# Will this change to a Trainium2 kernel pass its check?

The kernel runs 3 model parts in a row (qwen306, citri, f5) on the 8 cores of one Trainium2 chip. It is written with Tile and Bass and kept as a source tree under src/, which a build step joins into one file. The check builds it, runs it in the instruction-level simulator with the race detector on, and compares the outputs with a reference. The source before the change passes.

## The change

~~~diff
--- a/src/f5/config.py
+++ b/src/f5/config.py
@@ -4,6 +4,7 @@
 HID, HT = 2048, 16
 EPS = 1e-6
 SCALE = 0.125
+LATE = 6
 WARM = {"square": 6, "power": 4, "norm": 8, "gather": 32, "step": 2, "mix": 26}
 SHIFT_A, SCALE_A, GATE_A, SHIFT_M, SCALE_M, GATE_M = range(6)
 def source(i):
--- a/src/f5/mlp.py
+++ b/src/f5/mlp.py
@@ -2,7 +2,7 @@
 from src.common.mm import blocks, chain, cols, turn_blocks
 from src.common.order import Section
 from src.common.warm import warm
-from src.f5.config import GATE_A, GATE_M, HT, KT, SHIFT_M, WARM
+from src.f5.config import GATE_A, GATE_M, HT, KT, LATE, SHIFT_M, WARM
 from src.f5.norm import modulated
 ALU, ACT = mybir.AluOpType, mybir.ActivationFunctionType
 def mlp(k):
@@ -46,25 +46,22 @@
         s.pe.need(*gelu)
         downs = [k.stream.use(s, f"fdown{j}") for j in range(4)]
         s.dve.need(xb)
-        turned = []
-        def rows_out(half):
-            s.pe.need(turned[half])
-            rows = ar.bank16(half)[0:64, 0:512]
-            s.act.need(s.pe(turn_blocks(s, rows, [f["y2T"][:, 4 * half + i, :] for i in range(4)])))
-            m = s.act(nc.scalar.copy(f[f"y2n{half}"][:], rows))
-            s.ends_at(m, f[f"y2n{half}"], f["y2T"], ar.psum[0])
+        done = []
         for i in range(KT):
             pairs = [(cols(blocks(downs[kk // 4][0].t, 4)[:, kk % 4, :], i), f["hid"][:, kk, :]) for kk in range(HT)]
-            m = chain(s, tile(ar.bank(6 + i // 4), i % 4), pairs, [downs[kk // 4][1] for kk in range(HT)])
-            if i == 5:
-                rows_out(0)
-            if i % 4 == 3:
+            m = chain(s, tile(ar.bank(6 + i // LATE), i % LATE), pairs, [downs[kk // 4][1] for kk in range(HT)])
+            if i + 1 in (LATE, KT):
                 last = s.pe(m)
-                s.dve.need(last)
-                for j in range(i - 3, i + 1):
-                    y = s.dve(nc.vector.scalar_tensor_tensor(out=f["y2T"][:, j, :], in0=tile(ar.bank(6 + j // 4), j % 4), scalar=gate(GATE_M, j), in1=f["xb"][:, j, :], op0=ALU.mult, op1=ALU.add))
-                turned.append(y)
-        rows_out(1)
+                done.append(last)
+        for part, (c0, c1) in enumerate(((0, LATE), (LATE, KT))):
+            s.dve.need(done[part])
+            for i in range(c0, c1):
+                y = s.dve(nc.vector.scalar_tensor_tensor(out=f["y2T"][:, i, :], in0=tile(ar.bank(6 + part), i - c0), scalar=gate(GATE_M, i), in1=f["xb"][:, i, :], op0=ALU.mult, op1=ALU.add))
+            s.pe.need(y)
+            rows = ar.bank16(part)[0:64, 0 : 128 * (c1 - c0)]
+            s.act.need(s.pe(turn_blocks(s, rows, [f["y2T"][:, i, :] for i in range(c0, c1)])))
+            m = s.act(nc.scalar.copy(f[f"y2n{part}"][:], rows))
+            s.ends_at(m, f[f"y2n{part}"], f["y2T"], ar.psum[0])
         for j in range(4):
             k.stream.free(s, f"fup{j}", up)
             k.stream.free(s, f"fdown{j}", last)
--- a/src/f5/output.py
+++ b/src/f5/output.py
@@ -1,8 +1,8 @@
+from src.f5.config import LATE
 def store(k):
     nc, f, out = k.nc, k.f, k.outs[2]
     with k.tc.If(nc.sync.partition_id() == 0):
-        for half in range(2):
-            cols = slice(512 * half, 512 * half + 512)
-            nc.sync.dma_start(out=out[0:64, cols], in_=f[f"y2n{half}"][:])
-            nc.sync.dma_start(out=out[64:512, cols].rearrange("(r t) d -> t r d", t=64), in_=f[f"y2all{half}"][:, 1:8])
+        for part, (c0, c1) in enumerate(((0, 128 * LATE), (128 * LATE, 1024))):
+            nc.sync.dma_start(out=out[0:64, c0:c1], in_=f[f"y2n{part}"][:])
+            nc.sync.dma_start(out=out[64:512, c0:c1].rearrange("(r t) d -> t r d", t=64), in_=f[f"y2all{part}"][:, 1:8])
 
--- a/src/f5/plan.py
+++ b/src/f5/plan.py
@@ -1,4 +1,5 @@
 from src.common.arena import BF16, F32, P
+from src.f5.config import LATE
 KEPT = {
     "turn": (5504, [P, P], BF16),
     "cosT": (6144, [P, 512], BF16),
@@ -38,8 +39,10 @@
     "hid": (67840, [P, 16, 64], BF16),
     "y2T": (69888, [P, 8, 64], BF16),
     "x16": (71168, [P, 8, 64], BF16),
-    **{f"y2n{i}": (53376 + 1024 * i, [64, 512], BF16) for i in range(2)},
-    **{f"y2all{i}": (36864 + 8192 * i, [64, 8, 512], BF16) for i in range(2)},
+    "y2n0": (53376, [64, 128 * LATE], BF16),
+    "y2n1": (54912, [64, 1024 - 128 * LATE], BF16),
+    "y2all0": (36864, [64, 8, 128 * LATE], BF16),
+    "y2all1": (49152, [64, 8, 1024 - 128 * LATE], BF16),
 }
 def loads(ins):
     def cut(k, a=0, b=None):
~~~

## Review

The change splits y2T at column tile 6 instead of 4 and moves the turning after the chain loop. What does src/f5/mlp.py look like before the change, and which sections, banks and waits surround the down projection?

~~~text
$ cat -n src/f5/mlp.py | sed -n '1,80p'
1	from concourse import mybir
2	from src.common.mm import blocks, chain, cols, turn_blocks
3	from src.common.order import Section
4	from src.common.warm import warm
5	from src.f5.config import GATE_A, GATE_M, HT, KT, SHIFT_M, WARM
6	from src.f5.norm import modulated
7	ALU, ACT = mybir.AluOpType, mybir.ActivationFunctionType
8	def mlp(k):
9	    nc, f, c, ar = k.nc, k.f, k.consts, k.arena
10	    tile = lambda bank, i: cols(bank, i, 64)
11	    gate = lambda chunk, i: f["mod"][:, 8 * chunk + i : 8 * chunk + i + 1]
12	    with Section(k, "f5_mlp") as s:
13	        wo = [k.stream.use(s, f"fwo{j}") for j in range(2)]
14	        warm(k, s, WARM["mix"], 5)
15	        s.pe.need(*[x for _, x in wo])
16	        for i in range(KT):
17	            m = chain(s, tile(ar.bank(0), i), [(cols(blocks(wo[r // 4][0].t, 4)[:, r % 4, :], i), f["mA"][:, r, :]) for r in range(KT)])
18	        last = s.pe(m)
19	        s.sp.need(last)
20	        nc.scalar.preload_act_table(ACT.Gelu_apprx_tanh)
21	        s.dve.need(last)
22	        x16 = []
23	        for i in range(KT):
24	            x2 = s.dve(nc.vector.scalar_tensor_tensor(out=f["x2"][:, i, :], in0=tile(ar.bank(0), i), scalar=gate(GATE_A, i), in1=f["xb"][:, i, :], op0=ALU.mult, op1=ALU.add))
25	            if i % 2:
26	                s.act.need(x2)
27	                x16.append(s.act(nc.scalar.copy(f["x16"][:, i - 1 : i + 1, :], f["x2"][:, i - 1 : i + 1, :])))
28	        for j in range(2):
29	            k.stream.free(s, f"fwo{j}", last)
30	        s.ends_at(last, f["mA"])
31	        s.dve.need(x2)
32	        h = modulated(k, s, f["x2"][:], f["x16"], KT, x16, f["h2"], 1, SHIFT_M, 2)
33	        for i in range(KT):
34	            xb = s.dve(nc.vector.tensor_scalar(out=f["xb"][:, i, :], in0=f["x2"][:, i, :], scalar1=f["mb"][:, 8 + i : 9 + i], scalar2=None, op0=ALU.add))
35	        gelu = []
36	        for g in range(2):
37	            bank = ar.bank(4 + g)
38	            for i in range(8):
39	                item, loaded = k.stream.use(s, f"fup{2 * g + i // 4}")
40	                s.pe.need(loaded)
41	                chain(s, tile(bank, i), [(cols(blocks(item.t, KT)[:, kk, :], i % 4), f["h2"][:, kk, :]) for kk in range(KT)], h, more=True)
42	                m = nc.tensor.matmul(tile(bank, i), *c.bias_row("f5_b_up", 8 * g + i, 64), start=False, stop=True)
43	            up = s.pe(m)
44	            s.act.need(up)
45	            gelu.append(s.act(nc.scalar.activation(f["hid"][:, 8 * g : 8 * g + 8, :].rearrange("p k t -> p (k t)"), bank, ACT.Gelu_apprx_tanh)))
46	        s.pe.need(*gelu)
47	        downs = [k.stream.use(s, f"fdown{j}") for j in range(4)]
48	        s.dve.need(xb)
49	        turned = []
50	        def rows_out(half):
51	            s.pe.need(turned[half])
52	            rows = ar.bank16(half)[0:64, 0:512]
53	            s.act.need(s.pe(turn_blocks(s, rows, [f["y2T"][:, 4 * half + i, :] for i in range(4)])))
54	            m = s.act(nc.scalar.copy(f[f"y2n{half}"][:], rows))
55	            s.ends_at(m, f[f"y2n{half}"], f["y2T"], ar.psum[0])
56	        for i in range(KT):
57	            pairs = [(cols(blocks(downs[kk // 4][0].t, 4)[:, kk % 4, :], i), f["hid"][:, kk, :]) for kk in range(HT)]
58	            m = chain(s, tile(ar.bank(6 + i // 4), i % 4), pairs, [downs[kk // 4][1] for kk in range(HT)])
59	            if i == 5:
60	                rows_out(0)
61	            if i % 4 == 3:
62	                last = s.pe(m)
63	                s.dve.need(last)
64	                for j in range(i - 3, i + 1):
65	                    y = s.dve(nc.vector.scalar_tensor_tensor(out=f["y2T"][:, j, :], in0=tile(ar.bank(6 + j // 4), j % 4), scalar=gate(GATE_M, j), in1=f["xb"][:, j, :], op0=ALU.mult, op1=ALU.add))
66	                turned.append(y)
67	        rows_out(1)
68	        for j in range(4):
69	            k.stream.free(s, f"fup{j}", up)
70	            k.stream.free(s, f"fdown{j}", last)
71	        s.ends_at(y, f["x2"], f["xb"], f["mod"], f["mb"], f["mod1"], f["nrm"])
72	        s.ends_at(x16[-1], f["x16"])
73	        s.ends_at(up, f["h2"], c.rows[2])
74	        s.ends_at(last, f["hid"])
75	        s.ends_at(y, ar.psum[3], ar.psum[2], c.ident)
~~~

The change also moves y2n1 and y2all1 in src/f5/plan.py. Which offsets and shapes do the tiles of src/f5/plan.py have, and which of them lie in the byte ranges of the moved tiles?

~~~text
$ cat -n src/f5/plan.py | sed -n '1,80p'
1	from src.common.arena import BF16, F32, P
2	KEPT = {
3	    "turn": (5504, [P, P], BF16),
4	    "cosT": (6144, [P, 512], BF16),
5	    "sinT": (7168, [P, 512], BF16),
6	}
7	TABLE = {
8	    "cnat": (74240, [P, 2, 4, 32], BF16),
9	    "c32": (66048, [32, 2, 512], BF16),
10	    "spread": (68096, [32, P], BF16),
11	    "th": (58880, [P, 8], F32),
12	    "sc16": (58912, [P, 8], BF16),
13	    "modS": (58944, [P, 6], F32),
14	    "mod": (58976, [P, 48], F32),
15	    "mod1": (59168, [P, 16], F32),
16	    "mb": (59232, [P, 16], F32),
17	    "bk8": (59296, [P, 1], F32),
18	    "rs": (59328, [P, 1], F32),
19	    "xb": (0, [P, 8, 64], F32),
20	    "cen": (2048, [P, 8, 64], F32),
21	    "nrm": (4096, [P, 8, 64], F32),
22	    "sq": (6144, [P, 8, 64], BF16),
23	    "hS": (7168, [P, 8, 64], BF16),
24	    "hA": (8192, [P, 8, 8, 64], BF16),
25	    "qb": (16384, [P, 3, 512], BF16),
26	    "t1": (59392, [P, 2, 512], BF16),
27	    "t2": (61440, [P, 2, 512], BF16),
28	    "qkT": (63488, [P, 2, 512], BF16),
29	    "V": (65536, [P, 4, 128], BF16),
30	    "dg": (70912, [P, 64], F32),
31	    **{f"prob{i}": (20480 + 2048 * i, [P, 2, 512], BF16) for i in range(2)},
32	    "probT": (24576, [P, 2, 1024], BF16),
33	    "stat": (28672, [P, 32], F32),
34	    "mS": (28800, [P, 8, 64], BF16),
35	    "mA": (29824, [P, 8, 64], BF16),
36	    "x2": (30848, [P, 8, 64], F32),
37	    "h2": (66816, [P, 8, 64], BF16),
38	    "hid": (67840, [P, 16, 64], BF16),
39	    "y2T": (69888, [P, 8, 64], BF16),
40	    "x16": (71168, [P, 8, 64], BF16),
41	    **{f"y2n{i}": (53376 + 1024 * i, [64, 512], BF16) for i in range(2)},
42	    **{f"y2all{i}": (36864 + 8192 * i, [64, 8, 512], BF16) for i in range(2)},
43	}
44	def loads(ins):
45	    def cut(k, a=0, b=None):
46	        return lambda t: t[:].rearrange("p (k n) -> p k n", k=k)[:, :, a:b]
47	    def rows(w):
48	        return w.rearrange("(k p) n -> p k n", p=P)
49	    out = [(f"fmod{j}", 3072, [(cut(8), rows(ins["f5_w_mod"][:, 384 * j : 384 * (j + 1)]))]) for j in range(2)]
50	    out.append(("fqkv", 3072, [(cut(8, 128 * j, 128 * (j + 1)), rows(ins[f"f5_w_{n}"])) for j, n in enumerate("qkv")]))
51	    out += [(f"fwo{j}", 4096, [(cut(4), rows(ins["f5_w_o"][512 * j : 512 * (j + 1), :]))]) for j in range(2)]
52	    out += [(f"fup{j}", 4096, [(cut(8), rows(ins["f5_w_up"][:, 512 * j : 512 * (j + 1)]))]) for j in range(4)]
53	    out += [(f"fdown{j}", 4096, [(cut(4), rows(ins["f5_w_down"][512 * j : 512 * (j + 1), :]))]) for j in range(4)]
54	    return out
~~~

With the change y2n0 is at 53376 and y2n1 at 54912, y2all0 at 36864 and y2all1 at 49152, with other tiles of src/f5/plan.py below 36864 or from 58880 on. The change resizes y2n and y2all tiles and reuses bank16 views. Where in src/ are y2n, y2all, y2T, bank16 and the functions that use them named?

~~~text
$ grep -rnE 'y2n|y2all|y2T|bank16|turn_blocks|y2' src
src/citri/output.py:3:from src.common.mm import turn_blocks
src/citri/output.py:9:        s.act.need(s.pe(turn_blocks(s, ar.bank16(0), [t["y1T"][:, i, :] for i in range(CT)])))
src/citri/output.py:10:        m = s.act(nc.scalar.copy(t["y1all"][0:88, 0], ar.bank16(0)[0:88, 0:768]))
src/schedule.py:62:    halves = [(f[f"y2all{i}"][:], f[f"y2n{i}"][:]) for i in range(2)]
src/qwen306/mlp.py:3:from src.common.mm import blocks, chain, cols, turn_blocks
src/qwen306/mlp.py:102:            m = turn_blocks(s, cols(ar.bank16(0), kk), [q["y0T"][:, kk, :]])
src/qwen306/mlp.py:105:        out = s.act(nc.scalar.copy(q["y0n"][:], ar.bank16(0)))
src/qwen306/qkv.py:2:from src.common.mm import chain, cols, turn_blocks
src/qwen306/qkv.py:36:        bank = self.k.arena.bank16(TURN_X[i % 2])
src/qwen306/qkv.py:38:        self.pe_t[i] = s.pe(turn_blocks(s, bank, [q[f"xin{i}"][:, kk::8] for kk in range(KT)]))
src/qwen306/qkv.py:124:        bank = self.k.arena.bank16(TURN_HEADS)[:, 0:384]
src/qwen306/qkv.py:126:        self.pe_r[i] = s.pe(turn_blocks(s, bank, [cols(q["rop"][:, i % 2, :], h) for h in range(3)]))
src/qwen306/oproj.py:2:from src.common.mm import blocks, chain, cols, turn_blocks
src/qwen306/oproj.py:14:    turned = s.pe(turn_blocks(s, ar.bank16(4), [cols(q["xo"], kk) for kk in range(KT)]))
src/qwen306/oproj.py:17:    return s.act(nc.scalar.copy(q["xoT"][:].rearrange("p k n -> p (k n)"), ar.bank16(4)))
src/common/mm.py:11:def turn_blocks(s, bank, sources):
src/common/arena.py:28:    def bank16(self, i):
src/common/consts.py:55:        t = self.kit.arena.bank16(bank)[:, 0:n]
src/common/attend.py:29:            bank = self.k.arena.bank16(4 + b // 4)
src/common/attend.py:45:            dst, src = self.probT[:, t % 2, 256 * b : 256 * end], self.k.arena.bank16(4 + b // 4)[:, 0 : 256 * (end - b)]
src/f5/output.py:6:            nc.sync.dma_start(out=out[0:64, cols], in_=f[f"y2n{half}"][:])
src/f5/output.py:7:            nc.sync.dma_start(out=out[64:512, cols].rearrange("(r t) d -> t r d", t=64), in_=f[f"y2all{half}"][:, 1:8])
src/f5/mlp.py:2:from src.common.mm import blocks, chain, cols, turn_blocks
src/f5/mlp.py:52:            rows = ar.bank16(half)[0:64, 0:512]
src/f5/mlp.py:53:            s.act.need(s.pe(turn_blocks(s, rows, [f["y2T"][:, 4 * half + i, :] for i in range(4)])))
src/f5/mlp.py:54:            m = s.act(nc.scalar.copy(f[f"y2n{half}"][:], rows))
src/f5/mlp.py:55:            s.ends_at(m, f[f"y2n{half}"], f["y2T"], ar.psum[0])
src/f5/mlp.py:65:                    y = s.dve(nc.vector.scalar_tensor_tensor(out=f["y2T"][:, j, :], in0=tile(ar.bank(6 + j // 4), j % 4), scalar=gate(GATE_M, j), in1=f["xb"][:, j, :], op0=ALU.mult, op1=ALU.add))
src/f5/setup.py:2:from src.common.mm import blocks, chain, cols, turn_blocks
src/f5/setup.py:19:    s.dve.need(s.pe(turn_blocks(s, ar.bank16(7), [f["cnat"][:, j, i, :] for j in range(2) for i in range(4)])))
src/f5/setup.py:20:    m = s.dve(nc.vector.tensor_copy(f["c32"][:].rearrange("p j n -> p (j n)"), ar.bank16(7)[0:32, :]))
src/f5/plan.py:39:    "y2T": (69888, [P, 8, 64], BF16),
src/f5/plan.py:41:    **{f"y2n{i}": (53376 + 1024 * i, [64, 512], BF16) for i in range(2)},
src/f5/plan.py:42:    **{f"y2all{i}": (36864 + 8192 * i, [64, 8, 512], BF16) for i in range(2)},
src/f5/attention.py:3:from src.common.mm import blocks, chain, cols, turn_blocks
src/f5/attention.py:47:    turned = s.pe(turn_blocks(s, ar.bank16(5), [cols(f["qb"][:, 2, :], i) for i in range(QT)]))
src/f5/attention.py:49:    v = s.act(nc.scalar.copy(f["V"][:].rearrange("p i n -> p (i n)"), ar.bank16(5)[:, 0:512]))
~~~

The grep showed src/schedule.py line 62 and src/f5/output.py lines 6 and 7 as other users of both halves. The Section import in src/f5/mlp.py names src/common/order.py. How do Section, need, ends_at and the engine call record waits and releases, and does moving a need ahead of later instructions on the same engine change what those wait for?

~~~text
$ cat -n src/common/order.py | sed -n '1,45p'
1	from typing import NamedTuple
2	class Mark(NamedTuple):
3	    lane: object
4	    n: int
5	class Lane:
6	    def __init__(self, engine, sem):
7	        self.engine, self.sem, self.n, self.seen = engine, sem, 0, {}
8	    def __call__(self, inst):
9	        inst.then_inc(self.sem, 1)
10	        self.n += 1
11	        return Mark(self, self.n)
12	    def need(self, *marks):
13	        for m in marks:
14	            if m is not None and self.seen.get(m.lane, 0) < m.n:
15	                self.engine.wait_ge(m.lane.sem, m.n)
16	                self.seen[m.lane] = m.n
17	class Section:
18	    def __init__(self, kit, name):
19	        self.kit, self.name, nc = kit, name, kit.nc
20	        self.pe = Lane(nc.tensor, kit.sems["pe"])
21	        self.act = Lane(nc.scalar, kit.sems["act"])
22	        self.dve = Lane(nc.vector, kit.sems["dve"])
23	        self.pool = Lane(nc.gpsimd, kit.sems["pool"])
24	        self.sp = Lane(nc.sync, kit.sems["sp"])
25	        self.dmas, self.ends, self.done = {}, {}, {}
26	    def __enter__(self):
27	        self.guard = self.kit.tc.tile_critical(name=self.name, done=self.done)
28	        self.guard.__enter__()
29	        return self
30	    def dma(self, sem, out, in_, engine=None):
31	        lane = self.dmas.setdefault(id(sem), Lane(None, sem))
32	        (engine or self.kit.nc.sync).dma_start(out=out, in_=in_).then_inc(sem, 16)
33	        lane.n += 16
34	        return Mark(lane, lane.n)
35	    def ends_at(self, mark, *tensors):
36	        for t in tensors:
37	            self.ends[id(t)] = (t, mark)
38	    def __exit__(self, *exc):
39	        if exc[0] is None:
40	            for t, mark in self.ends.values():
41	                self.done.setdefault((mark.lane.sem, mark.n), []).append(t[:])
42	            for lane in (self.pe, self.act, self.dve, self.pool, self.sp, *self.dmas.values()):
43	                if lane.n:
44	                    self.done.setdefault((lane.sem, lane.n), [])
45	        return self.guard.__exit__(*exc)
~~~

Section shows that a need emits, for a mark its lane has not yet seen, a wait on the lane's engine at its place in order, and ends_at keeps the last mark per tensor. How does src/common/arena.py map bank and bank16 onto psum tiles, and how wide is one bank16 view against the 768 columns of the new first part?

~~~text
$ cat -n src/common/arena.py | sed -n '1,29p'
1	from concourse import mybir
2	BF16, F32 = mybir.dt.bfloat16, mybir.dt.float32
3	P = 128
4	RING = 126 * 1024
5	KEEP = RING
6	WORK = KEEP + 8192
7	TOTAL = 207 * 1024
8	class Arena:
9	    def __init__(self, nc, stack):
10	        self.nc = nc
11	        self.base = (nc.sbuf_base + 31) // 32 * 32
12	        stack.enter_context(nc.sbuf_tensor("arena", [P, TOTAL], mybir.dt.uint8))
13	        self.placed = {}
14	        self.warm = self.at("warm", [P, 512], BF16, KEEP + 4480)
15	        self.psum = [nc.alloc_psum_tensor(f"pair{i}", [P, 1024], F32) for i in range(4)]
16	    def at(self, name, shape, dtype, offset):
17	        size = 4 if dtype == F32 else 2
18	        for n in shape[1:]:
19	            size *= n
20	        assert offset + size <= TOTAL, (name, offset, size)
21	        t = self.nc.alloc_sbuf_tensor_at(name, list(shape), dtype, offset=self.base + offset)
22	        self.placed[name] = t
23	        return t
24	    def plan(self, table, prefix, base=WORK):
25	        return {n: self.at(f"{prefix}_{n}", shape, dtype, base + off) for n, (off, shape, dtype) in table.items()}
26	    def bank(self, i):
27	        return self.psum[i // 2][:, (i % 2) * 512 : (i % 2 + 1) * 512]
28	    def bank16(self, i):
29	        return self.bank(i).bitcast(BF16)
~~~

Arena shows psum pair 0 holding banks 0 and 1, pair 3 holding banks 6 and 7, and bank16 as a bitcast of 512 F32 columns, so 1024 BF16 columns hold 768. How do chain and turn_blocks in src/common/mm.py place their waits, start flags and sources?

~~~text
$ cat -n src/common/mm.py | sed -n '1,17p'
1	def chain(s, acc, pairs, ready=None, more=False):
2	    for i, (lhs, rhs) in enumerate(pairs):
3	        if ready:
4	            s.pe.need(ready[i])
5	        m = s.kit.nc.tensor.matmul(acc, lhs, rhs, start=i == 0, stop=not more and i == len(pairs) - 1)
6	    return m
7	def blocks(t, k):
8	    return t[:].rearrange("p (k n) -> p k n", k=k)
9	def cols(ap, i, n=128):
10	    return ap[:, n * i : n * i + n]
11	def turn_blocks(s, bank, sources):
12	    at = 0
13	    for x in sources:
14	        rows, width = x.shape[1], x.shape[0]
15	        m = s.kit.nc.tensor.transpose(bank[0:rows, at : at + width], x, s.kit.consts.ident[0:width, 0:width])
16	        at += width
17	    return m
~~~

The chain helper calls s.pe.need per pair when ready is given and sets start at pair zero, and turn_blocks writes 128 columns per source of y2T, so six sources fill 768 columns. What does src/schedule.py do with the halves of y2all and y2n near line 62?

~~~text
$ cat -n src/schedule.py | sed -n '1,68p'
1	from src.citri import output as citri_output
2	from src.citri import halo
3	from src.citri import plan as cplan
4	from src.citri.gate import gate
5	from src.citri.mix import mix
6	from src.common.arena import KEEP
7	from src.common.exchange import exchange
8	from src.f5 import attention as f5_attention
9	from src.f5 import mlp as f5_mlp
10	from src.f5 import output as f5_output
11	from src.f5 import plan as fplan
12	from src.qwen306 import mlp as qmlp
13	from src.qwen306 import output as qwen_output
14	from src.qwen306 import plan as qplan
15	from src.qwen306.attention import Woven
16	from src.qwen306.oproj import own_x
17	from src.qwen306.start import start, turn_vectors, vectors
18	def plans(k):
19	    plan = k.arena.plan
20	    k.q = plan(qplan.TABLE, "q") | plan(qplan.IN_RING, "q", 0)
21	    k.t = plan(cplan.TABLE, "c") | plan(cplan.IN_RING, "c", 0)
22	    k.f = plan(fplan.TABLE, "f") | plan(fplan.KEPT, "f", KEEP)
23	    k.stream.plan(qplan.loads(k.ins))
24	    k.stream.plan(cplan.loads(k.ins), cplan.ELSEWHERE)
25	    k.stream.plan(fplan.loads(k.ins))
26	def run(k):
27	    plans(k)
28	    qwen(k)
29	    citri(k)
30	    f5(k)
31	def qwen(k):
32	    q = k.q
33	    start(k)
34	    own_x(k)
35	    k.stream.fill("down2")
36	    vectors(k)
37	    woven = Woven(k)
38	    for half, stage in (("B", woven.first), ("A", woven.rest)):
39	        with exchange(k, q[f"mixR{half}"][:]) as x:
40	            stage()
41	            x.all_to_all([tuple(q[f"mix{side}{half}"][:].rearrange("p r h t -> p r (h t)") for side in "RS")], "R p S f -> S p R f")
42	    turn_vectors(k)
43	    qmlp.own_pass(k)
44	    qmlp.partner_pass(k)
45	    with exchange(k, k.t["eA"][:]) as x:
46	        qmlp.finish(k)
47	        halo.gather(k, x)
48	def citri(k):
49	    mix(k, 0, "fwo1")
50	    gate(k, 0, "fdown0")
51	    mix(k, 1, None)
52	    gate(k, 1, "fdown3")
53	def f5(k):
54	    f = k.f
55	    with exchange(k, f["hA"][:]) as x:
56	        f5_attention.enter(k)
57	        x.all_gather((f["hA"][:].rearrange("p r k t -> p r (k t)"), f["hS"][:].rearrange("p k t -> p (k t)"), "R p f -> S p R f"), hold=True)
58	    citri_output.turn_out(k)
59	    with exchange(k, f["mA"][:]) as x:
60	        f5_attention.attention(k)
61	        x.all_to_all([(f["mA"][:], f["mS"][:])], "R p S t -> S p R t")
62	    halves = [(f[f"y2all{i}"][:], f[f"y2n{i}"][:]) for i in range(2)]
63	    with exchange(k, *(out for out, _ in halves), stream="out", sems=2) as x:
64	        f5_mlp.mlp(k)
65	        qwen_output.store(k)
66	        citri_output.store(k)
67	        x.to_zero(*halves)
68	    f5_output.store(k)
~~~

The schedule puts f5_mlp.mlp inside an exchange whose halves are the pairs y2all and y2n, with x.to_zero sending them and f5_output.store after. How does src/common/exchange.py build to_zero, with which sizes, semaphores and waits, and does it depend on the shape of a half?

~~~text
$ cat -n src/common/exchange.py | sed -n '1,41p'
1	from contextlib import contextmanager
2	from concourse import mybir
3	from concourse.replica_groups import CoreAddress, get_dma_mask_from_physical, logical_to_physical_core_id
4	ALL = [list(range(8))]
5	@contextmanager
6	def exchange(k, *outs, stream=None, sems=1):
7	    with k.tc.collective(replica_groups=ALL, shared_outs=list(outs), sems=sems, stream=stream, alternate_barrier_sems=True) as cc:
8	        yield Group(k, cc)
9	class Group:
10	    def __init__(self, k, cc):
11	        self.k, self.cc, self.sem = k, cc, cc.sems[0]
12	    def all_to_all(self, pairs, pattern):
13	        inc = sum(self.cc.remote_dma_broadcast_einops(out, src, remote_sem=self.sem, rearrange=pattern) for out, src in pairs)
14	        self.cc.wait_inc(self.sem, inc, acquire=[out for out, _ in pairs])
15	    def all_gather(self, *moves, hold=False):
16	        inc = sum(self.cc.remote_dma_broadcast_einops(out, src, remote_sem=self.sem, repeat=pattern) for out, src, pattern in moves)
17	        self.cc.wait_inc(self.sem, inc, acquire=[out for out, _, _ in moves], block_collective=hold)
18	    def arms(self):
19	        for arm in self.k.tc.SwitchCoreId([mybir.EngineType.Pool]):
20	            rank, me = arm.logical % 8, arm.pa.phys
21	            def route(to, frm=me, arm=arm, rank=rank):
22	                phys = logical_to_physical_core_id(arm.logical - rank + to, arm.node_id_4)
23	                at = CoreAddress.from_physical(phys)
24	                return dict(pid=at.pnc, routing_id=at.rid, dma_engine_mask=get_dma_mask_from_physical(frm, phys))
25	            yield arm, rank, route
26	    def to_partner(self, out, src):
27	        for _, rank, route in self.arms():
28	            way = route(rank ^ 1)
29	            self.cc.remote_dma(out, src, remote_sem=self.sem, **way)
30	            got = way["dma_engine_mask"].bit_count()
31	        self.cc.wait_inc(self.sem, got, acquire=[out])
32	    def to_zero(self, *moves):
33	        for arm, rank, route in self.arms():
34	            if not rank:
35	                self.cc.wait_entry_barrier(synchronizes=[out for out, _ in moves])
36	            for sem, (out, src) in zip(self.cc.sems, moves):
37	                if rank:
38	                    self.cc.remote_dma(out[:, rank], src, remote_sem=sem, **route(0))
39	                else:
40	                    peers = [logical_to_physical_core_id(arm.logical + r, arm.node_id_4) for r in range(1, 8)]
41	                    self.cc.wait_inc(sem, sum(route(0, frm=p)["dma_engine_mask"].bit_count() for p in peers), acquire=[out])
~~~

The exchange showed to_zero sending one remote_dma per half on its own semaphore, with the awaited count a sum of mask bits that does not name the half's shape. The hazards are shared bytes of the moved y2all and y2n tiles, lost waits on banks 0, 1, 6 and 7, remote counts, and engine order. One named hazard is a bank that the turning now overwrites while another reader is live. Which banks does modulated in src/f5/norm.py write and read, and by which engines?

~~~text
$ cat -n src/f5/norm.py | sed -n '1,32p'
1	from concourse import mybir
2	from src.common.norm import mean_over_width, spread_rstd
3	from src.common.warm import warm
4	from src.f5.config import EPS, KT, WARM
5	ALU, ACT = mybir.AluOpType, mybir.ActivationFunctionType
6	def modulated(k, s, x, x16, tiles, ready, out, j, shift, bank):
7	    nc, f, ar = k.nc, k.f, k.arena
8	    cols = lambda name: f[name][:, 0:tiles, :]
9	    acc = ar.bank(bank)[:, 0:64]
10	    mean = mean_over_width(k, s, acc, [x16[:, i % tiles, :] for i in range(KT)], ready)
11	    warm(k, s, WARM["square"], 4)
12	    s.dve.need(mean)
13	    wide = acc.unsqueeze(1).to_broadcast([128, tiles, 64])
14	    cen = s.dve(nc.vector.scalar_tensor_tensor(out=cols("cen"), in0=wide, scalar=-1.0, in1=x, op0=ALU.mult, op1=ALU.add))
15	    s.act.need(cen)
16	    sq = s.act(nc.scalar.activation(cols("sq"), cols("cen"), ACT.Square))
17	    wide, m = spread_rstd(k, s, [f["sq"][:, i % tiles, :] for i in range(KT)], [sq] * KT, 64, 1.0, EPS, bank + 1, f["rs"], f["dg"], WARM["power"], 4)
18	    warm(k, s, WARM["norm"], 4)
19	    s.dve.need(m, cen)
20	    m = s.dve(nc.vector.tensor_tensor(out=cols("nrm"), in0=cols("cen"), in1=wide.unsqueeze(1).to_broadcast([128, tiles, 64]), op=ALU.mult))
21	    s.dve.need(m)
22	    s.act.need(m)
23	    h = []
24	    for i in range(KT):
25	        nrm, gain, bias = f["nrm"][:, i % tiles, :], f["mod1"][:, 8 * j + i : 8 * j + i + 1], f["mod"][:, 8 * shift + i : 8 * shift + i + 1]
26	        if i in (1, 4, 6):
27	            h.append(s.act(nc.scalar.activation(out[:, i, :], nrm, ACT.Identity, bias=bias, scale=gain)))
28	        else:
29	            h.append(s.dve(nc.vector.tensor_scalar(out=out[:, i, :], in0=nrm, scalar1=gain, scalar2=bias, op0=ALU.mult, op1=ALU.add)))
30	    s.ends_at(m, f["cen"], f["sq"], ar.psum[bank // 2])
31	    s.dve.need(h[6])
32	    return h
~~~

modulated, as called on line 32 of src/f5/mlp.py, uses banks 2 and 3 for its sums and passes 4 to warm. How remote_dma splits bytes was not read and stays open. Banks, bytes, waits and engine order come out closed on the lines read. Does the changed kernel pass the check?

## Verdict

1. The change splits the y2 columns 6+2 instead of 4+4 and turns both parts after the down chains.
2. Bytes: y2all0 takes 8*768*2=12288 from 36864, ending at 49152; y2all1 takes 8*256*2=4096, ending at 53248. y2n0 takes 1536 from 53376, y2n1 512 from 54912, ending at 55424. No overlap; f5 plan.py lists no other tile there.
3. Banks: six 64-column F32 tiles fill 384 of 512 in bank 6, tiles 6 and 7 lie in bank 7. The turning writes 768 of 1024 BF16 columns (arena.py 26-29, mm.py 11-17).
4. Waits: before, rows_out(half) waited for turned[half]. Now DVE waits for done[part], marks after chains 5 and 7; PE waits for y, DVE's last write of the part; ACT waits for the turning (order.py 12-16). Bank 0's earlier DVE reads (mlp.py 24) precede y.
5. Order: DVE needs chains already ahead on PE, and PE needs DVE work that waits for those chains and for DVE's own earlier xb (mlp.py 48), so no cycle.
6. Remote: each half keeps its semaphore and mask-bit count (exchange.py 32-41), and the entry barrier covers both outputs.
7. The weightiest risk, a transfer split depending on shape, was not read and stays open; it likely does no harm. Store columns match the plan.

Forecast: passes.

## The check

~~~text
tile_stack_qwen306_citri_f5.py: 34 modules, 1622 lines
Relative error of output 0 in the simulator: 2.907e-03
Relative error of output 1 in the simulator: 3.430e-03
Relative error of output 2 in the simulator: 4.259e-03
1 passed
~~~

## What the pass rests on

The run answered that the changed kernel passes, with output 2 at a relative error of 4.259e-03. Which line of the changed src/f5/mlp.py makes PE wait for y, and which other PE waits lie between it and the up projection?

~~~text
$ cat -n src/f5/mlp.py | sed -n '35,72p'
35	        gelu = []
36	        for g in range(2):
37	            bank = ar.bank(4 + g)
38	            for i in range(8):
39	                item, loaded = k.stream.use(s, f"fup{2 * g + i // 4}")
40	                s.pe.need(loaded)
41	                chain(s, tile(bank, i), [(cols(blocks(item.t, KT)[:, kk, :], i % 4), f["h2"][:, kk, :]) for kk in range(KT)], h, more=True)
42	                m = nc.tensor.matmul(tile(bank, i), *c.bias_row("f5_b_up", 8 * g + i, 64), start=False, stop=True)
43	            up = s.pe(m)
44	            s.act.need(up)
45	            gelu.append(s.act(nc.scalar.activation(f["hid"][:, 8 * g : 8 * g + 8, :].rearrange("p k t -> p (k t)"), bank, ACT.Gelu_apprx_tanh)))
46	        s.pe.need(*gelu)
47	        downs = [k.stream.use(s, f"fdown{j}") for j in range(4)]
48	        s.dve.need(xb)
49	        done = []
50	        for i in range(KT):
51	            pairs = [(cols(blocks(downs[kk // 4][0].t, 4)[:, kk % 4, :], i), f["hid"][:, kk, :]) for kk in range(HT)]
52	            m = chain(s, tile(ar.bank(6 + i // LATE), i % LATE), pairs, [downs[kk // 4][1] for kk in range(HT)])
53	            if i + 1 in (LATE, KT):
54	                last = s.pe(m)
55	                done.append(last)
56	        for part, (c0, c1) in enumerate(((0, LATE), (LATE, KT))):
57	            s.dve.need(done[part])
58	            for i in range(c0, c1):
59	                y = s.dve(nc.vector.scalar_tensor_tensor(out=f["y2T"][:, i, :], in0=tile(ar.bank(6 + part), i - c0), scalar=gate(GATE_M, i), in1=f["xb"][:, i, :], op0=ALU.mult, op1=ALU.add))
60	            s.pe.need(y)
61	            rows = ar.bank16(part)[0:64, 0 : 128 * (c1 - c0)]
62	            s.act.need(s.pe(turn_blocks(s, rows, [f["y2T"][:, i, :] for i in range(c0, c1)])))
63	            m = s.act(nc.scalar.copy(f[f"y2n{part}"][:], rows))
64	            s.ends_at(m, f[f"y2n{part}"], f["y2T"], ar.psum[0])
65	        for j in range(4):
66	            k.stream.free(s, f"fup{j}", up)
67	            k.stream.free(s, f"fdown{j}", last)
68	        s.ends_at(y, f["x2"], f["xb"], f["mod"], f["mb"], f["mod1"], f["nrm"])
69	        s.ends_at(x16[-1], f["x16"])
70	        s.ends_at(up, f["h2"], c.rows[2])
71	        s.ends_at(last, f["hid"])
72	        s.ends_at(y, ar.psum[3], ar.psum[2], c.ident)
~~~

The lines answered it: line 60 is the PE wait for y, and after line 46 the chains of lines 50 to 52 name only the marks of the down items. Which lines of lib/concourse/race_detector.pyi tell when an access is checked, during the run or after it?

~~~text
$ grep -rnE 'def |online|after the run|raise' lib/concourse/race_detector.pyi
(library or docs, not printed)
~~~

When an access is checked, during the run or after it, stays open. Without line 60, does the check report RaceCondition on y2T, or a read of bytes that another tensor wrote?

Line 60 of src/f5/mlp.py, s.pe.need(y), guards the PE transposes of y2T against DVE's writes in line 59. DVE waits on line 57 for the chain marks made on line 54, and after line 46 no other line of the section gives PE a wait on DVE. Without it, DVE likely has written columns of part 0 while PE still runs chains 6 and 7, so the transposes of y2T[:, 0:6] read bytes whose writes nothing orders before them. The race detector should name that pair; part 1 would likely be read before DVE writes it.

~~~diff
--- a/src/f5/mlp.py
+++ b/src/f5/mlp.py
@@ -57,7 +57,6 @@
             s.dve.need(done[part])
             for i in range(c0, c1):
                 y = s.dve(nc.vector.scalar_tensor_tensor(out=f["y2T"][:, i, :], in0=tile(ar.bank(6 + part), i - c0), scalar=gate(GATE_M, i), in1=f["xb"][:, i, :], op0=ALU.mult, op1=ALU.add))
-            s.pe.need(y)
             rows = ar.bank16(part)[0:64, 0 : 128 * (c1 - c0)]
             s.act.need(s.pe(turn_blocks(s, rows, [f["y2T"][:, i, :] for i in range(c0, c1)])))
             m = s.act(nc.scalar.copy(f[f"y2n{part}"][:], rows))
~~~

The build should succeed and the run should fail with RaceCondition on f_y2T, between a DVE scalar_tensor_tensor write of line 59 and a PE transpose read of line 62, likely in part 0.

~~~text
tile_stack_qwen306_citri_f5.py: 34 modules, 1621 lines
E   concourse.bass_interp.WorkerRaceCondition: Worker process crashed during simulation: 1 (exit code 1), 2 (exit code 1), 3 (exit code 1), 4 (exit code 1), 5 (exit code 1), 6 (exit code 1), 7 (exit code 1), 8 (exit code 1)
E   Worker 1 raised bass_rust.RaceCondition: Single-core race (core 0)
E   READ(timed_kernel/f_y2T_224) without proper synchronization with prior op WRITE(timed_kernel/f_y2T_224) which is DVE instruction #402, but this READ is only synchronized with DVE instructions through #393.
E   Prior Instruction I-6642 : DVE TensorScalarPtr wait:S[lane_act]>=180 out=[dt.bfloat16@timed_kernel/f_y2T_224_set:[[512, 128], [1, 64]]] in=[dt.float32@pair3_set:[[1024, 128], [1, 64]], dt.float32@timed_kernel/f_mod_198_set+40:[[48, 128], [1, 1]], dt.float32@timed_kernel/f_xb_203_set:[[512, 128], [1, 64]]] op0=AluOpType.mult reverse0=False op1=AluOpType.add reverse1=False apply_transpose=False is_tensor_scalar_addr=False is_scalar_tensor_tensor=True is_tensor_tensor_scan=False negate_second_output=False  update:S[lane_dve]++1 layer=timed_kernel
E   Current Instruction I-6648 :  PE Matmult out=[dt.bfloat16@pair0_set:[[2048, 64], [1, 128]]] in=[dt.bfloat16@timed_kernel/ident_97_set:[[128, 128], [1, 128]], dt.bfloat16@timed_kernel/f_y2T_224_set:[[512, 128], [1, 64]]] start_tensor_calc=True stop_tensor_calc=True is_transpose=True tile_size=(128, 64) tile_position=(0, 0)  layer=timed_kernel
E   Prior WRITE AP: PhysicalAccessPattern(ap=[[512, 128], [1, 64]], offset=0, dtype=dt.bfloat16, dynamic_ap_info=None, memref='timed_kernel/f_y2T_224', memsetref='timed_kernel/f_y2T_224_set', shape_register=None, bass_ap=None)
E   Current READ AP: PhysicalAccessPattern(ap=[[512, 128], [1, 64]], offset=0, dtype=dt.bfloat16, dynamic_ap_info=None, memref='timed_kernel/f_y2T_224', memsetref='timed_kernel/f_y2T_224_set', shape_register=None, bass_ap=None)
E   Shadow view of prior WRITE:2468
E   Shadow view of current READ:2468
E   Prior Instruction Traceback:
E     File "test_sim_stack_qwen306_citri_f5.py", line 1161, in test_tile_stack_qwen306_citri_f5
E       _rtest()
E     File "test_sim_stack_qwen306_citri_f5.py", line 867, in test_tile_stack_qwen306_citri_f5
E       _ret = tile_stack_qwen306_citri_f5_kernel(tc, ins, outs)
E     File "src/main.py:12, in tile_stack_qwen306_citri_f5_kernel
E       schedule__run(common_kit__Kit(tc, ins, outs, stack))
E     File "src/schedule.py:30, in schedule__run
E       schedule__f5(k)
E     File "src/schedule.py:64, in schedule__f5
E       f5_mlp__mlp(k)
E     File "src/f5/mlp.py:59, in f5_mlp__mlp
E       y = s.dve(nc.vector.scalar_tensor_tensor(out=f["y2T"][:, i, :], in0=tile(ar.bank(6 + part), i - c0), scalar=gate(f5_config__GATE_M, i), in1=f["xb"][:, i, :], op0=f5_mlp__ALU.mult, op1=f5_mlp__ALU.add))
E   Current Instruction Traceback:
E     File "test_sim_stack_qwen306_citri_f5.py", line 1161, in test_tile_stack_qwen306_citri_f5
E       _rtest()
E     File "test_sim_stack_qwen306_citri_f5.py", line 867, in test_tile_stack_qwen306_citri_f5
E       _ret = tile_stack_qwen306_citri_f5_kernel(tc, ins, outs)
E     File "src/main.py:12, in tile_stack_qwen306_citri_f5_kernel
E       schedule__run(common_kit__Kit(tc, ins, outs, stack))
E     File "src/schedule.py:30, in schedule__run
E       schedule__f5(k)
E     File "src/schedule.py:64, in schedule__f5
E       f5_mlp__mlp(k)
E     File "src/f5/mlp.py:61, in f5_mlp__mlp
E       s.act.need(s.pe(common_mm__turn_blocks(s, rows, [f["y2T"][:, i, :] for i in range(c0, c1)])))
E     File "src/common/mm.py:15, in common_mm__turn_blocks
E       m = s.kit.nc.tensor.transpose(bank[0:rows, at : at + width], x, s.kit.consts.ident[0:width, 0:width])
E   caused by RuntimeError: in instruction I-6648: OpDebugInfo(OpDebugInfoData { op_name: None, tensorizer_id: None, filename: Some("tile_stack_qwen306_citri_f5.py"), lineno: Some(271), bass_funcname: Some("common_mm__turn_blocks"), kernel_name: Some("test_tile_stack_qwen306_citri_f5:timed_kernel"), 
E   (The other workers' errors are in this exception's `raised`, and on stderr.)
1 failed
~~~

## Why

In the changed src/f5/mlp.py, DVE writes the y2T columns of a part (line 59), and s.pe.need(y) on line 60 makes PE wait on lane_dve for the last of those writes before line 62 transposes the columns. With line 60 the check passed. With only that line removed, the run failed with RaceCondition: a PE read of f_y2T at offset 0 was synchronized with DVE instructions through #393, while the write was #402. The runs do not isolate the other choices: the resized y2n and y2all tiles, the 6+2 split over banks 6 and 7, and the transfers of to_zero. In these runs, transposes of y2T that waited for DVE's last write of their columns held, and the version without that wait raced.

Read before the verdict: src/f5/mlp.py:1-80, src/f5/plan.py:1-80, src/common/order.py:1-45, src/common/arena.py:1-29, src/common/mm.py:1-17, src/schedule.py:1-68, src/common/exchange.py:1-41, src/f5/norm.py:1-32.
